# Will this change to a Trainium2 kernel pass its check?

The kernel runs 3 model parts in a row (tinyllama, hgrn, minicpm2) on the 8 cores of one Trainium2 chip. It is written with Tile and Bass and kept as a source tree under src/, which a build step joins into one file. The check builds it, runs it in the instruction-level simulator with the race detector on, and compares the outputs with a reference. The source before the change passes.

## The change

~~~diff
--- a/src/common/boxes.py
+++ b/src/common/boxes.py
@@ -27,9 +27,11 @@
         self.row_turn[c] += 1
         return box[:]
     def outputs(self):
+        flat = self.hidden(COUNT - 1)[0:BLOCK].rearrange("p r i t -> p (r i t)")
         n = CORES * 2 * P
-        flat = [self.hid[0:BLOCK, i * n : (i + 1) * n] for i in range(self.hid.shape[1] // n)]
-        return [x.rearrange("p (r f) -> p r f", r=CORES) for x in flat]
+        spare = self.wide[COUNT - 1][self.turn[COUNT - 1] % 2]
+        places = [flat[:, i : i + n] for i in range(0, flat.shape[1], n)] + [spare[0:BLOCK].rearrange("p r j t -> p (r j t)")]
+        return [x.rearrange("p (r f) -> p r f", r=CORES) for x in places]
     def spare(self, c):
         n = CORES * 2
         return self.hid[:, n * STARTS[c] : n * (STARTS[c] + WIDTHS[c])].rearrange("p (r j t) -> p r j t", r=CORES, j=2)
--- a/src/minicpm2/ffn.py
+++ b/src/minicpm2/ffn.py
@@ -16,7 +16,7 @@
     return [
         Load(w_down, strips(w_down[:, 0 : HID_TILES - 1, :], rows(src[0:full, :]), 3) + strips(w_down[SKIP:P, HID_TILES - 1, :], src[full:HID, :], 3)),
     ]
-def run(kit):
+def run(kit, meanwhile):
     nc = kit.nc
     gate, up = kit.kept.pop("m_w_gu")
     x1 = kit.kept["m_x1"]
@@ -40,6 +40,7 @@
     nc.scalar.activation(act[:], both[:, 0], ACT.Silu)
     nc.vector.tensor_mul(hid[:], act[:], both[:, 1])
     down(kit, kit.kept.pop("m_w_down"), hid)
+    meanwhile()
 def down(kit, w_down, hid):
     nc = kit.nc
     last, got = kit.take("m_last"), kit.boxes.next(0, B, KT)
--- a/src/schedule.py
+++ b/src/schedule.py
@@ -38,8 +38,7 @@
         with tc.manual_schedule(engines={PE, POOL}):
             first_loads(kit)
             first_layer(kit)
-            second_layer(kit)
-            third_layer(kit)
+            third_layer(kit, second_layer(kit))
 def first_loads(kit):
     push = kit.stream.push
     push(t_embed.loads(kit))
@@ -97,25 +96,20 @@
     t_ffn.close(kit, 1)
     h_enter.send(kit, 1)
     h_enter.send_sums(kit, 1)
-    h_oproj.run(kit, 0)
     push(m_ffn.loads(kit) + m_qkv.loads(kit) + m_oproj.loads(kit), after=project(kit, 1))
-    behind = h_ffn.gate_up(kit, 0)
-    behind.held = True
-    up = behind.steps()
-    steps.run(up[:2])
-    h_oproj.run(kit, 1)
-    behind.held = False
-    behind.send()
-    steps.run(up[2:])
-    ahead = h_ffn.gate_up(kit, 1)
-    up = ahead.steps()
+    for c in range(COUNT):
+        h_oproj.run(kit, c)
+    behind, ahead = (h_ffn.gate_up(kit, c) for c in range(COUNT))
+    steps.run(behind.steps()[:2])
     m_setup.blanks(kit)
-    steps.run(up)
-    with kit.tc.issue_after(ahead.made.ins):
+    steps.run(ahead.steps())
+    steps.run(behind.steps()[2:])
+    with kit.tc.issue_after(behind.made.ins):
         m_qkv.double(kit)
-    for c in range(COUNT):
-        steps.run(h_ffn.down(kit, c).steps())
+    rest = h_ffn.down(kit, 0).steps()
+    steps.run(h_ffn.down(kit, 1).steps())
     m_qkv.enter(kit)
+    return rest
 def project(kit, c):
     groups = h_project.steps(kit, c)
     first = groups[0]()
@@ -123,16 +117,15 @@
     steps.run(groups[1:])
     h_oproj.send(kit, c, after=kept)
     return first
-def third_layer(kit):
+def third_layer(kit, rest):
     done = Outputs(kit)
-    toks = [done.turn(c, kit.kept["h_y"][c]) for c in range(COUNT)]
     outputs.store_kept(kit, 0, kit.outs[0])
     kit.stream.push(m_cache.value_loads(kit) + m_ffn.down_loads(kit), after=m_qkv.run(kit))
     m_attention.scores(kit)
     m_attention.mix(kit)
-    mark = m_oproj.run(kit, meanwhile=lambda: outputs.store_kept(kit, 1, kit.outs[0]))
+    mark = m_oproj.run(kit, meanwhile=lambda: steps.run(rest))
     for c in range(COUNT):
-        done.store(c, toks[c], kit.outs[1], after=mark)
-    m_ffn.run(kit)
+        done.store(c, done.turn(c, kit.kept["h_y"][c]), kit.outs[1], after=mark)
+    m_ffn.run(kit, meanwhile=lambda: outputs.store_kept(kit, 1, kit.outs[0]))
     m_close.run(kit)
 
~~~

## Review

The change moves the second layer's half 0 down projection into the third layer's output projection and relocates the output staging in boxes.py. Which memory does Boxes hold in src/common/boxes.py?

~~~text
$ cat -n src/common/boxes.py | sed -n '1,80p'
1	from src.common.arena import Buf, each
2	from src.common.chunks import BLOCK, COUNT, STARTS, T, TOKENS, WIDTHS
3	from src.common.types import BF16, CORES, P
4	HID_TILES = 4
5	PLAN = [
6	    *[b for i in range(2) for b in each(f"box{i}", (P, CORES, 2, T), BF16, "start", "end")],
7	    *[b for i in range(2) for b in each(f"row_box{i}", (CORES, 2, T), BF16, "start", "end")],
8	    Buf("hid_box", (P, CORES * HID_TILES * TOKENS), BF16, "start", "end"),
9	]
10	class Boxes:
11	    def __init__(self, arena):
12	        self.wide = [[arena.take(f"box{i}{c}") for i in range(2)] for c in range(COUNT)]
13	        self.rows = [[arena.take(f"row_box{i}{c}") for i in range(2)] for c in range(COUNT)]
14	        self.hid = arena.take("hid_box")
15	        self.turn, self.row_turn = [0] * COUNT, [0] * COUNT
16	    def all(self):
17	        pairs = [box for kind in (self.wide, self.rows) for pair in kind for box in pair]
18	        return [box[:] for box in (*pairs, self.hid)]
19	    def next(self, c, width=None, parts=2):
20	        box = self.wide[c][self.turn[c] % 2]
21	        self.turn[c] += 1
22	        width = width or WIDTHS[c]
23	        flat = box[:].rearrange("p r j t -> p (r j t)")
24	        return flat[:, 0 : CORES * parts * width].rearrange("p (r j t) -> p r j t", r=CORES, j=parts)
25	    def next_row(self, c):
26	        box = self.rows[c][self.row_turn[c] % 2]
27	        self.row_turn[c] += 1
28	        return box[:]
29	    def outputs(self):
30	        n = CORES * 2 * P
31	        flat = [self.hid[0:BLOCK, i * n : (i + 1) * n] for i in range(self.hid.shape[1] // n)]
32	        return [x.rearrange("p (r f) -> p r f", r=CORES) for x in flat]
33	    def spare(self, c):
34	        n = CORES * 2
35	        return self.hid[:, n * STARTS[c] : n * (STARTS[c] + WIDTHS[c])].rearrange("p (r j t) -> p r j t", r=CORES, j=2)
36	    def hidden(self, c):
37	        n = CORES * HID_TILES
38	        return self.hid[:, n * STARTS[c] : n * (STARTS[c] + WIDTHS[c])].rearrange("p (r i t) -> p r i t", r=CORES, i=HID_TILES)
~~~

Boxes holds two wide boxes and two row boxes per chunk and one hid_box; outputs() cut all columns of hid_box into places and will now use hidden(COUNT - 1) plus the next wide box. Its buffers have stage names as lifetimes. How does src/common/arena.py turn these stages into offsets?

~~~text
$ cat -n src/common/arena.py | sed -n '1,80p'
1	from dataclasses import dataclass
2	from concourse import mybir
3	from src.common.chunks import BLOCK, COUNT, H, fill
4	from src.common.epochs import INDEX
5	ALIGN = 64
6	LIMIT = 212_736
7	SMALL = 1024
8	SEED = 7
9	@dataclass(frozen=True)
10	class Buf:
11	    name: str
12	    shape: tuple
13	    dtype: object
14	    born: str
15	    dies: str
16	    @property
17	    def bytes(self):
18	        n = mybir.dt.size(self.dtype)
19	        for extent in self.shape[1:]:
20	            n *= extent
21	        return -(-n // ALIGN) * ALIGN
22	    def meets(self, other):
23	        return INDEX[self.born] <= INDEX[other.dies] and INDEX[other.born] <= INDEX[self.dies]
24	def each(name, shape, dtype, born, dies):
25	    return [Buf(f"{name}{c}", fill(shape, c), dtype, born, dies) for c in range(COUNT)]
26	def split_col(name, born, dies):
27	    out = each(name, (BLOCK, H), mybir.dt.float32, born, dies)
28	    return out + [Buf(f"{name}{c}_split", fill((BLOCK, 2, H), c), mybir.dt.bfloat16, born, dies) for c in range(COUNT)]
29	def fit(order):
30	    at, top, placed = {}, 0, []
31	    for b in order:
32	        spot = 0
33	        for lo, hi in sorted((at[p.name], at[p.name] + p.bytes) for p in placed if p.meets(b)):
34	            if spot + b.bytes <= lo:
35	                break
36	            spot = max(spot, hi)
37	        at[b.name] = spot
38	        top = max(top, spot + b.bytes)
39	        placed.append(b)
40	    return at, top
41	def pack(bufs, rounds=600):
42	    order = sorted(bufs, key=lambda b: (b.bytes < SMALL, INDEX[b.born] - INDEX[b.dies], -b.bytes))
43	    large = sum(b.bytes >= SMALL for b in bufs)
44	    at, top = fit(order)
45	    seed = SEED
46	    for _ in range(rounds):
47	        if top <= LIMIT:
48	            break
49	        seed = (seed * 1103515245 + 12345) % 2**31
50	        i, j = seed // 7 % large, seed // 7919 % large
51	        trial = list(order)
52	        trial.insert(j, trial.pop(i))
53	        found = fit(trial)
54	        if found[1] <= top:
55	            order, (at, top) = trial, found
56	    assert top <= LIMIT, f"the plan needs {top} bytes a partition"
57	    return at
58	class Arena:
59	    def __init__(self, pool, bufs):
60	        self.pool, self.bufs, self.at = pool, {b.name: b for b in bufs}, pack(bufs)
61	        assert len(self.bufs) == len(bufs), "two buffers of one name"
62	    def take(self, name):
63	        b = self.bufs.pop(name)
64	        return self.pool.tile(list(b.shape), b.dtype, name=name, offset=self.at[name])
65	    def again(self, name):
66	        b = self.bufs[name]
67	        return self.pool.tile(list(b.shape), b.dtype, name=name, offset=self.at[name])
68	    def take_chunks(self, name, count):
69	        return [self.take(f"{name}{i}") for i in range(count)]
~~~

The change passes the remaining half 0 steps to m_oproj.run as meanwhile. At which point does src/minicpm2/oproj.py run meanwhile, and what does it return as mark?

~~~text
$ cat -n src/minicpm2/oproj.py | sed -n '1,60p'
1	from src.common.matmul import accumulate
2	from src.common.stream import whole
3	from src.common.types import ALU, CORES, P
4	from src.minicpm2.config import B, DEPTH, E, G, KT
5	def loads(kit):
6	    kit.kept["m_w_o"] = w = kit.take("m_w_o")
7	    return [whole(w, kit.ins["minicpm2_w_o"].rearrange("(g e) n -> e g n", e=E), 3)]
8	def run(kit, meanwhile):
9	    nc = kit.nc
10	    w, mix, part, got = kit.kept.pop("m_w_o"), kit.take("m_mix"), kit.take("m_part"), kit.boxes.next(0, B, KT)
11	    one = kit.bank("acc", [E, B * G])
12	    nc.tensor.matmul(one[:], kit.kept["m_mats"][1][:], kit.kept["m_halves"][:], start=True, stop=True)
13	    nc.vector.tensor_copy(mix[:].rearrange("e b g -> e (b g)"), one[:])
14	    ps = kit.bank("acc", [P, KT, B])
15	    for m in range(KT):
16	        accumulate(nc, ps[:, m, :], [(w[:, g, m * P : (m + 1) * P], mix[:, :, g]) for g in range(G)])
17	    nc.scalar.copy(part[:], ps[:])
18	    kit.line.gather(got, part[:])
19	    meanwhile()
20	    kit.kept["m_x1"] = x1 = kit.take("m_x1")
21	    return add_parts(kit, got, kit.kept["m_x"], x1[:])
22	def add_parts(kit, got, x, out):
23	    nc = kit.nc
24	    ps = kit.bank("acc", [P, KT, B])
25	    mark = accumulate(nc, ps[:].rearrange("p k b -> p (k b)"), [(kit.consts.ident[:], got[:, r].rearrange("p k b -> p (k b)")) for r in range(CORES)])
26	    nc.vector.scalar_tensor_tensor(out, ps[:], DEPTH, x, ALU.mult, ALU.add)
27	    return mark
~~~

m_oproj.run calls meanwhile at line 19 after its gather, so h_y0 is now completed inside it. What do enter, double and run in src/minicpm2/qkv.py do with h_y of both chunks?

~~~text
$ cat -n src/minicpm2/qkv.py | sed -n '1,80p'
1	from src.common import norms
2	from src.common.chunks import COUNT, WIDTHS
3	from src.common.matmul import accumulate
4	from src.common.stream import Load
5	from src.common.types import ACT, P
6	from src.common.weights import rows
7	from src.minicpm2.config import B, D, E, G, KT, OWNERS, PAIRS, PAST, SCALE
8	Q, K = G * 2 * E, 2 * E
9	def loads(kit):
10	    kit.kept["m_w_once"] = once = kit.take("m_w_once")
11	    q, k, v = (rows(kit.ins[f"minicpm2_w_{name}"]) for name in "qkv")
12	    n = G * E
13	    return [Load(once, ((once[:, :, 0:n], q), (once[:, :, n : n + E], k), (once[:, :, n + E :], v)))]
14	def double(kit):
15	    once, w = kit.kept.pop("m_w_once"), kit.take("m_w_qkv")
16	    heads = once[:, :, 0 : (G + 1) * E].rearrange("p k (g e) -> p k g e", e=E)
17	    twice = w[:, :, 0 : Q + K].rearrange("p k (g d e) -> p k g d e", g=G + 1, d=2)
18	    for d in range(2):
19	        kit.nc.vector.tensor_copy(twice[:, :, :, d, :], heads)
20	    kit.nc.vector.tensor_copy(w[:, :, Q + K :], once[:, :, (G + 1) * E :])
21	    kit.kept["m_w_qkv"] = w
22	def enter(kit):
23	    x = kit.boxes.next(COUNT - 1, B)
24	    last = kit.take("m_x_own")
25	    kit.nc.vector.tensor_copy(last[:], kit.kept["h_y"][COUNT - 1][:, :, WIDTHS[-1] - B :])
26	    kit.line.gather(x, last[:])
27	    kit.kept["m_x"] = x[:, 0:OWNERS].rearrange("p r j t -> p (r j) t")
28	def run(kit):
29	    nc = kit.nc
30	    x, w = kit.kept["m_x"], kit.kept.pop("m_w_qkv")
31	    rot = kit.kept["m_mats"][0]
32	    sq, xg, rstd, col = (kit.take(f"m_{name}") for name in ("sq", "xg", "rstd", "rstd_col"))
33	    nc.vector.tensor_mul(xg[:], x, kit.vectors.cols_of("m_g_a", KT).unsqueeze(2).to_broadcast([P, KT, B]))
34	    nc.scalar.activation(sq[:], x, ACT.Square)
35	    sums = kit.bank("tr", [B, 1])
36	    first = accumulate(nc, sums[:], [(sq[:, k, :], kit.consts.ones_col[:]) for k in range(KT)])
37	    norms.finish(kit, col[:], sums[:], 1.0 / D)
38	    halves = kit.take("m_rstd_split")
39	    norms.split(kit, col[:], halves)
40	    ps = kit.bank("acc", [P, G + 1, B])
41	    for g in range(G + 1):
42	        accumulate(nc, ps[:, g, :], [(w[:, k, g * P : (g + 1) * P], xg[:, k, :]) for k in range(KT)])
43	    norms.spread(kit, halves, rstd[:])
44	    raw, turned = kit.take("m_raw"), kit.bank("acc", [P, G + 1, B])
45	    nc.vector.tensor_mul(raw[:], ps[:], rstd[:].unsqueeze(1).to_broadcast([P, G + 1, B]))
46	    nc.tensor.matmul(turned[:], rot[:], raw[:], start=True, stop=True)
47	    place(kit, turned)
48	    values(kit, xg, w, col)
49	    return first
50	def place(kit, turned):
51	    nc, qb, kT = kit.nc, kit.kept["m_qb"], kit.kept["m_kT"]
52	    slots = qb[:].rearrange("p (i s) -> p i s", s=2 * G * (PAIRS + 1))
53	    for half in range(2):
54	        part = slice(E * half, E * half + E)
55	        src = turned[part].rearrange("p g (i d) -> p d i g", d=2)[:, half]
56	        nc.vector.tensor_scalar_mul(slots[part, :, G * half : G * half + G], src[:, :, 0:G], SCALE)
57	        nc.vector.tensor_copy(kT[part, :, PAST], src[:, :, G])
58	def values(kit, xg, w, col):
59	    nc = kit.nc
60	    v_new, v_rep = kit.take("m_v_new"), kit.take("m_v_rep")
61	    ps = kit.bank("acc", [B, E])
62	    accumulate(nc, ps[:], [(xg[:, k, :], w[:, k, Q + K :]) for k in range(KT)])
63	    nc.scalar.mul(v_new[:], ps[:].unsqueeze(1).to_broadcast([B, 2, E]), col[:])
64	    rep = kit.bank("acc", [v_rep.shape[0], P])
65	    nc.tensor.matmul(rep[:], kit.kept["m_mats"][2][:], v_new[:], start=True, stop=True)
66	    nc.scalar.copy(v_rep[:], rep[:])
67	    kit.kept["m_v_rep"] = v_rep
~~~

enter takes the last-chunk box before Outputs reads turn. Arena places buffers by INDEX of stages from src/common/epochs.py. In which order are the stages listed there, so that lifetimes of tiles read late by half 0 can be judged?

~~~text
$ grep -rnE . src/common/epochs.py
1:ORDER = (
2:    "start",
3:    "t_qkv",
4:    "t_attend",
5:    "t_mix",
6:    "t_ffn",
7:    "t_wave0",
8:    "t_wave1",
9:    "t_wave2",
10:    "t_wave3",
11:    "h_project",
12:    "h_mix",
13:    "h_ffn",
14:    "h_ffn1",
15:    "h_close",
16:    "m_qkv",
17:    "m_attend",
18:    "m_mix",
19:    "m_ffn",
20:    "m_close",
21:    "end",
22:)
23:INDEX = {name: i for i, name in enumerate(ORDER)}
~~~

Half 0 of the second layer now finishes inside m_oproj.run, reading h_w_down, h_x1 and writing h_y0. Until which stage does src/hgrn/plan.py keep these tiles?

~~~text
$ cat -n src/hgrn/plan.py | sed -n '1,70p'
1	from src.common import weights
2	from src.common.arena import Buf, each, split_col
3	from src.common.chunks import T, WIDEST
4	from src.common.types import BF16, CORES, F32, P
5	from src.hgrn.config import CH, CT, D, HID, HID_TILES, KT, OWN, PAD
6	SCRATCH = ("pre", "keep", "lose")
7	PLAN = [
8	    *weights.bufs("h_w_yuf", KT, 3 * CH + PAD, 1, "t_attend", "h_mix"),
9	    Buf("h_w_o", (CT, 2 * CORES, OWN), BF16, "t_attend", "h_ffn"),
10	    *weights.bufs("h_w_gate", KT, HID, 1, "t_attend", "h_ffn1"),
11	    *weights.bufs("h_w_up", KT, HID, 1, "t_attend", "h_ffn1"),
12	    *weights.bufs("h_w_down", CORES * len(HID_TILES), OWN, 1, "t_wave3", "h_close"),
13	    Buf("h_half_bias", (CT, 2), F32, "start", "h_mix"),
14	    *each("h_sq0", (P, 2, T), BF16, "t_wave0", "h_mix"),
15	    *each("h_ss0", (1, 2, T), BF16, "t_wave0", "h_mix"),
16	    *split_col("h_rstd0_col", "h_project", "h_mix"),
17	    *each("h_rstd0", (P, T), F32, "h_project", "h_mix"),
18	    *[Buf(f"h_{name}{m}", (CT, 3 if name == "pre" else 1, WIDEST), F32, "h_project", "h_mix") for m in range(2) for name in SCRATCH],
19	    *[b for m in range(2) for b in each(f"h_trail{m}_", (CT, 1, T), F32, "h_project", "h_mix")],
20	    *each("h_mixT", (CT, 2, T), BF16, "h_project", "h_mix"),
21	    *each("h_x1", (P, 2, T), F32, "h_mix", "h_close"),
22	    *each("h_sq", (P, 2, T), BF16, "h_mix", "h_ffn"),
23	    *each("h_gx", (P, 2, T), BF16, "h_mix", "h_ffn1"),
24	    *each("h_ss", (1, 2, T), BF16, "h_mix", "h_ffn1"),
25	    *split_col("h_rstd_col", "h_ffn", "h_ffn1"),
26	    *each("h_rstd", (P, T), F32, "h_ffn", "h_ffn1"),
27	    *each("h_hid", (P, len(HID_TILES), T), BF16, "h_ffn", "h_close"),
28	    *each("h_y", (P, 2, T), BF16, "h_ffn", "m_close"),
29	]
~~~

h_w_down and h_x1 die at h_close while their half 0 readers now run at m_mix. Third-layer tiles are taken while half 0 of the second layer is unfinished. Which stages does src/minicpm2/plan.py give them?

~~~text
$ cat -n src/minicpm2/plan.py | sed -n '1,80p'
1	from src.common import weights
2	from src.common.arena import Buf
3	from src.common.types import BF16, CORES, F32, P
4	from src.minicpm2.config import B, D, E, G, HEADS, HID, HID_TILES, KT, PAIRS, PAST, POS_TILES
5	ROW = PAST + 1
6	QKV = G * 2 * E + 2 * E + E
7	PLAN = [
8	    Buf("m_v_sb", (P, B, POS_TILES * E), BF16, "h_close", "m_attend"),
9	    Buf("m_kT", (P, PAIRS, ROW), BF16, "t_mix", "m_attend"),
10	    Buf("m_w_once", (P, KT, (G + 2) * E), BF16, "h_ffn", "h_ffn1"),
11	    Buf("m_w_qkv", (P, KT, QKV), BF16, "h_ffn1", "m_qkv"),
12	    Buf("m_w_o", (E, G, D), BF16, "h_ffn", "m_mix"),
13	    *weights.bufs("m_w_gate", KT, HID, 1, "h_mix", "m_ffn"),
14	    *weights.bufs("m_w_up", KT, HID, 1, "h_mix", "m_ffn"),
15	    Buf("m_w_down", (P, HID_TILES, D), BF16, "h_close", "m_ffn"),
16	    Buf("m_rot", (P, P), BF16, "start", "m_qkv"),
17	    Buf("m_pick", (P, E), BF16, "start", "m_mix"),
18	    Buf("m_spread", (B, HEADS), BF16, "start", "m_attend"),
19	    Buf("m_qb", (P, (PAIRS + 1) * HEADS), BF16, "h_ffn1", "m_attend"),
20	    Buf("m_x_own", (P, 2, B), BF16, "h_close", "m_qkv"),
21	    Buf("m_sq", (P, KT, B), BF16, "m_qkv", "m_ffn"),
22	    Buf("m_xg", (P, KT, B), BF16, "m_qkv", "m_qkv"),
23	    Buf("m_rstd_col", (B, 1), F32, "m_qkv", "m_qkv"),
24	    Buf("m_rstd_split", (B, 2, 1), BF16, "m_qkv", "m_qkv"),
25	    Buf("m_rstd", (P, B), F32, "m_qkv", "m_qkv"),
26	    Buf("m_raw", (P, G + 1, B), BF16, "m_qkv", "m_qkv"),
27	    Buf("m_v_new", (B, 2, E), BF16, "m_qkv", "m_attend"),
28	    Buf("m_v_rep", (HEADS, P), BF16, "m_qkv", "m_attend"),
29	    Buf("m_p", (HEADS, ROW), BF16, "m_attend", "m_attend"),
30	    Buf("m_top", (HEADS, 1), F32, "m_attend", "m_attend"),
31	    Buf("m_sum", (HEADS, 1), F32, "m_attend", "m_attend"),
32	    Buf("m_pT", (P, POS_TILES + 3, HEADS), BF16, "m_attend", "m_attend"),
33	    Buf("m_diag", (HEADS, 2, HEADS), BF16, "h_ffn1", "m_attend"),
34	    Buf("m_halves", (P, HEADS), BF16, "m_attend", "m_mix"),
35	    Buf("m_mix", (E, B, G), BF16, "m_mix", "m_mix"),
36	    Buf("m_part", (P, KT, B), BF16, "m_mix", "m_ffn"),
37	    Buf("m_x1", (P, KT, B), F32, "m_mix", "m_close"),
38	    Buf("m_gx", (P, KT, B), BF16, "m_ffn", "m_ffn"),
39	    Buf("m_sq2", (P, KT, B), BF16, "m_ffn", "m_ffn"),
40	    Buf("m_rstd2", (B, 1), F32, "m_ffn", "m_ffn"),
41	    Buf("m_rstd2_split", (B, 2, 1), BF16, "m_ffn", "m_ffn"),
42	    Buf("m_rstd_t", (P, B), F32, "m_ffn", "m_ffn"),
43	    Buf("m_both", (P, 2, HID_TILES, B), F32, "m_ffn", "m_ffn"),
44	    Buf("m_act", (P, HID_TILES, B), F32, "m_ffn", "m_ffn"),
45	    Buf("m_hid", (P, HID_TILES, B), BF16, "m_ffn", "m_ffn"),
46	    Buf("m_last", (P, KT, B), BF16, "m_ffn", "m_close"),
47	    Buf("m_y", (P, KT, B), BF16, "m_close", "end"),
48	    Buf("m_y_tok", (B, D), BF16, "m_close", "end"),
49	]
~~~

The sizes of m_p, m_pT and h_w_down depend on constants that were not shown. What are HEADS, PAST, POS_TILES, HID_TILES, KT and the other sizes in the config files?

~~~text
$ grep -rnE '^[A-Z_, 0-9]+ = ' src
src/minicpm2/config.py:2:B = 24
src/minicpm2/config.py:3:PAIRS = 12
src/minicpm2/config.py:4:D = 1536
src/minicpm2/config.py:5:KT = 12
src/minicpm2/config.py:6:G = 3
src/minicpm2/config.py:7:E = 64
src/minicpm2/config.py:8:PAST = 640
src/minicpm2/config.py:9:POS_TILES = 5
src/minicpm2/config.py:10:HEADS = B * G
src/minicpm2/config.py:11:HID = 480
src/minicpm2/config.py:12:HID_TILES = 4
src/minicpm2/config.py:13:SCALE = 0.125
src/minicpm2/config.py:14:DEPTH = 0.194
src/minicpm2/config.py:15:OWNERS = 6
src/minicpm2/config.py:16:SHARDS = {
src/minicpm2/plan.py:5:ROW = PAST + 1
src/minicpm2/plan.py:6:QKV = G * 2 * E + 2 * E + E
src/minicpm2/plan.py:7:PLAN = [
src/minicpm2/ffn.py:7:STARTS = [*range(0, (HID_TILES - 1) * P, P), HID - P]
src/minicpm2/ffn.py:8:SKIP = (HID_TILES - 1) * P - STARTS[-1]
src/minicpm2/cache.py:4:LOADS = 4
src/minicpm2/qkv.py:8:Q, K = G * 2 * E, 2 * E
src/common/outputs.py:4:PLAN = [
src/common/arena.py:5:ALIGN = 64
src/common/arena.py:6:LIMIT = 212_736
src/common/arena.py:7:SMALL = 1024
src/common/arena.py:8:SEED = 7
src/common/banks.py:2:BANK_BYTES = 2048
src/common/banks.py:3:RINGS = {"acc": (0, 1, 2, 3, 4, 5), "wide": (0, 2, 4), "tr": (6, 7)}
src/common/stream.py:3:RING = 24
src/common/stream.py:4:SYNC = mybir.DependencyInfo(mybir.DependencyClass.Sync, mybir.DependencyReason.DATA)
src/common/epochs.py:1:ORDER = (
src/common/epochs.py:23:INDEX = {name: i for i, name in enumerate(ORDER)}
src/common/consts.py:4:MASKED = -1.0e30
src/common/consts.py:5:PLAN = [
src/common/chunks.py:1:TOKENS = 384
src/common/chunks.py:2:WIDTHS = (256, 128)
src/common/chunks.py:3:STARTS = (0, 256)
src/common/chunks.py:4:COUNT = len(WIDTHS)
src/common/chunks.py:5:WIDEST = max(WIDTHS)
(93 lines in all)
~~~

Widths are 256 and 128, so hidden(1) yields two places of 2048 and the wide box one, and three places are enough. Constants and shared work tiles are also packed. Which buffers and numeric constants do the files of src/common define?

~~~text
$ grep -rnE 'Buf\(|each\(|split_col\(|def bufs|for .* in range\(parts|^(P|CORES)\b|P, CORES|PLAN|WORK|\.bufs' src/common
src/common/outputs.py:4:PLAN = [
src/common/outputs.py:5:    *each("y_tok", (BLOCK, H, 2 * P), BF16, "h_ffn1", "m_close"),
src/common/outputs.py:6:    *each("y_keep", (P, CORES, 2, T), BF16, "h_project", "m_ffn"),
src/common/outputs.py:7:    Buf("y_all", (BLOCK, max(BLOCKS), CORES * 2 * P), BF16, "h_close", "m_close"),
src/common/arena.py:24:def each(name, shape, dtype, born, dies):
src/common/arena.py:25:    return [Buf(f"{name}{c}", fill(shape, c), dtype, born, dies) for c in range(COUNT)]
src/common/arena.py:26:def split_col(name, born, dies):
src/common/arena.py:27:    out = each(name, (BLOCK, H), mybir.dt.float32, born, dies)
src/common/arena.py:28:    return out + [Buf(f"{name}{c}_split", fill((BLOCK, 2, H), c), mybir.dt.bfloat16, born, dies) for c in range(COUNT)]
src/common/arena.py:60:        self.pool, self.bufs, self.at = pool, {b.name: b for b in bufs}, pack(bufs)
src/common/arena.py:61:        assert len(self.bufs) == len(bufs), "two buffers of one name"
src/common/arena.py:63:        b = self.bufs.pop(name)
src/common/arena.py:66:        b = self.bufs[name]
src/common/consts.py:5:PLAN = [
src/common/consts.py:6:    Buf("ident", (P, P), BF16, "start", "end"),
src/common/consts.py:7:    Buf("mask", (P, P), BF16, "start", "t_attend"),
src/common/consts.py:8:    Buf("turn", (P, P), BF16, "start", "m_attend"),
src/common/consts.py:9:    Buf("ones_col", (P, 1), BF16, "start", "end"),
src/common/consts.py:10:    Buf("minus_half", (P, 1), F32, "start", "end"),
src/common/consts.py:11:    Buf("vec_rows", (P, P), BF16, "start", "t_mix"),
src/common/consts.py:12:    Buf("vecs", (P, P), F32, "start", "end"),
src/common/weights.py:5:    return [(n * i // parts, n * (i + 1) // parts) for i in range(parts)]
src/common/weights.py:8:def bufs(name, k, n, parts, born, dies, p=P):
src/common/weights.py:10:    return [Buf(f"{name}.{i}", (p, b - a, n), BF16, born, ends[i]) for i, (a, b) in enumerate(part_sizes(k, parts))]
src/common/weights.py:14:        self.tiles = tiles or [kit.take(f"{name}.{i}") for i in range(parts)]
src/common/boxes.py:5:PLAN = [
src/common/boxes.py:6:    *[b for i in range(2) for b in each(f"box{i}", (P, CORES, 2, T), BF16, "start", "end")],
src/common/boxes.py:7:    *[b for i in range(2) for b in each(f"row_box{i}", (CORES, 2, T), BF16, "start", "end")],
src/common/boxes.py:8:    Buf("hid_box", (P, CORES * HID_TILES * TOKENS), BF16, "start", "end"),
src/common/workspace.py:5:PLAN = [
src/common/workspace.py:6:    *[Buf(f"glu_both{i}", (P, 2, WIDEST), F32, "start", "end") for i in range(RING)],
src/common/workspace.py:7:    *[Buf(f"glu_act{i}", (P, WIDEST), F32, "start", "end") for i in range(RING)],
src/common/types.py:5:P = 128
src/common/types.py:6:CORES = 8
src/common/glu.py:12:        return [*[lambda n=n: self.wave(n, parts) for n in range(parts)], self.settle]
src/common/norms.py:32:        for i in range(parts):
src/common/norms.py:44:    for i in range(parts):
~~~

The plan sizes also need the constants of the hgrn config, which the capitals-only listing skipped or cut. What are OWN, KT, HID, CT, CH, PAD, D and the tile lists in src/hgrn?

~~~text
$ grep -rnE '^[A-Z_]+(, [A-Z_]+)* *= |^RING' src/hgrn/config.py
2:D = 1536
3:KT = 12
4:OWNERS = 6
5:OWN = 256
6:CH = 192
7:CT = 96
8:PAD = 128 - CT
9:HID = 512
10:HID_TILES = (0, 128, 256, 384)
11:SHIFT = 1.5
12:SHARDS = {
~~~

By first fit h_w_down seems above the third-layer tiles, given small workspace. The change also moves h_oproj.run(0) after project(1) and its pushes. Which tiles does src/hgrn/oproj.py read in run?

~~~text
$ cat -n src/hgrn/oproj.py | sed -n '1,50p'
1	from src.common import norms
2	from src.common.exchange import ROWS
3	from src.common.matmul import accumulate
4	from src.common.stream import Load
5	from src.common.types import ACT, ALU, CORES, P
6	from src.common.weights import rows
7	from src.hgrn.config import CT, D, OWN
8	def loads(kit):
9	    kit.kept["h_w_o"] = w = kit.take("h_w_o")
10	    src = kit.ins["hgrn_w_o"][:, kit.own_clipped(OWN, D)]
11	    return [Load(w, ((w[:], rows(src, CT)),))]
12	def send(kit, c, after):
13	    got = kit.boxes.next(c)[0:CT]
14	    kit.line.gather(got, kit.kept["h_mixT"][c][:], after=after)
15	    kit.kept.setdefault("h_mix_all", []).append(got)
16	def run(kit, c):
17	    nc = kit.nc
18	    w, mix, y = kit.kept["h_w_o"], kit.kept["h_mix_all"][c], kit.kept["t_y"][c]
19	    t = mix.shape[-1]
20	    ps = kit.bank("acc", [P, 2, t])
21	    x1, sq, gx, ss = (kit.take(f"h_{name}{c}") for name in ("x1", "sq", "gx", "ss"))
22	    for j in range(2):
23	        accumulate(nc, ps[:, j, :], [(w[:, 2 * r + i, j * P : (j + 1) * P], mix[:, r, i, :]) for r in range(CORES) for i in range(2)])
24	    for j in range(2):
25	        nc.vector.scalar_tensor_tensor(x1[:, j, :], ps[:, j, :], kit.vectors.col("h_b_o", j), y[:, j, :], ALU.add, ALU.add)
26	        nc.vector.tensor_scalar_mul(gx[:, j, :], x1[:, j, :], kit.vectors.col("h_g_m", j))
27	    nc.scalar.activation(sq[:], x1[:], ACT.Square)
28	    gx_all, ss_all = kit.boxes.next(c), kit.boxes.next_row(c)
29	    kit.line.gather(gx_all, gx[:])
30	    norms.square_sums(kit, [sq[:, j, :] for j in range(2)], ss[:])
31	    kit.line.gather(ss_all, ss[:], ROWS)
32	    kit.kept.setdefault("h_x1", []).append(x1)
33	    kit.kept.setdefault("h_feed", []).append((gx_all, ss_all))
~~~

h_oproj.run takes tiles born at h_mix and sends from them. The packing result depends on the count of workspace tiles: what is RING in src/common/workspace.py, and are there further buffers there?

~~~text
$ grep -rnE . src/common/workspace.py
1:from src.common.arena import Buf
2:from src.common.chunks import WIDEST
3:from src.common.types import F32, P
4:RING = 2
5:PLAN = [
6:    *[Buf(f"glu_both{i}", (P, 2, WIDEST), F32, "start", "end") for i in range(RING)],
7:    *[Buf(f"glu_act{i}", (P, WIDEST), F32, "start", "end") for i in range(RING)],
8:]
9:class Ring:
10:    def __init__(self, arena, *names):
11:        self.arena, self.names, self.turn = arena, names, 0
12:    def take(self):
13:        i = self.turn % RING
14:        self.turn += 1
15:        return [self.arena.again(f"{name}{i}") for name in self.names]
~~~

Those lines gave RING = 2 with no further workspace buffers. Bodies of m_setup, m_close, hgrn/project.py and hgrn/enter.py stay unread. Does the changed kernel pass the check?

## Verdict

1. The change finishes half 0 of the second layer inside m_oproj.run line 19, moves h_oproj.run(0) behind project(1), and stages outputs in hidden(1) and a chunk 1 box.
2. Lifetime weighs most: h_w_down and h_x1 die at h_close in hgrn/plan.py, yet are read at m_mix, so the hazard is an overlapping later tile. With RING = 2, first fit puts, counted above the permanent large buffers (57344), h_w_down at 100672 to 117056 and h_x1 half 0 at 117056 to 119104. m_p and m_pT lie at 36928 to 39424, m_x1 at 1024, and m_v_sb starts at 120128. The small tiles were not all placed; they likely fit lower. The plan likely stays below LIMIT, so no shuffle.
3. Output places: hidden(1) is 4096 wide, two places of 2048, and the box is the third. enter has advanced turn, so the spare box is h_feed[1], not m_x. Each core has read both by the end of down(1), then enter sends the last B columns of h_y1, and mark needs every core's later gather. hidden(0) is untouched.
4. Order: h_feed and h_y remain indexed 0, 1. Box turns are per chunk, unchanged.
5. The unread bodies of setup, close, project and enter stay open, weighed small. Likely passes.

Forecast: passes.

## The check

~~~text
tile_stack_tinyllama_hgrn_minicpm2.py: 47 modules, 1573 lines
Relative error of output 0 in the simulator: 4.787e-03
Relative error of output 1 in the simulator: 6.377e-03
Relative error of output 2 in the simulator: 6.126e-03
1 passed
~~~

## What the pass rests on

The changed kernel passed, which does not show why. The old outputs() began at column 0 of hid_box, which is hidden(0), and down(0) now reads hidden(0) inside m_oproj.run line 19, after the gather at line 18. Is the move of the output places to hidden(COUNT - 1) what keeps other cores' output writes off those late reads?

Two of the three output places lie in hidden(COUNT - 1), which every core has finished reading before its m_qkv.enter gather. With hidden(0) they would lie where down(0) reads after the core's own m_oproj gather is issued. A peer's output gather waits for the peer's mark, which needs this core's m_oproj gather but nothing after it. So the remote write and the down(0) matmul reads should be unordered.

~~~diff
--- a/src/common/boxes.py
+++ b/src/common/boxes.py
@@ -27,7 +27,7 @@
         self.row_turn[c] += 1
         return box[:]
     def outputs(self):
-        flat = self.hidden(COUNT - 1)[0:BLOCK].rearrange("p r i t -> p (r i t)")
+        flat = self.hidden(0)[0:BLOCK].rearrange("p r i t -> p (r i t)")
         n = CORES * 2 * P
         spare = self.wide[COUNT - 1][self.turn[COUNT - 1] % 2]
         places = [flat[:, i : i + n] for i in range(0, flat.shape[1], n)] + [spare[0:BLOCK].rearrange("p r j t -> p (r j t)")]
~~~

Data race: the race detector should raise RaceCondition on hid_box between an output gather of one core and the matmul reads of pair at src/common/glu.py line 90 on another core.

~~~text
tile_stack_tinyllama_hgrn_minicpm2.py: 47 modules, 1573 lines
E   concourse.bass_interp.WorkerRaceCondition: Worker process crashed during simulation: 1 (exit code 1), 2 (exit code 1), 3 (exit code 1), 4 (exit code 1), 5 (exit code 1), 6 (exit code 1), 7 (exit code 1), 8 (exit code 1)
E   Worker 1 raised bass_rust.RaceCondition: Multi-core race on hid_box_108: prior op issued by core 0, current op issued by core 6 (detected on core 0)
E   WRITE(hid_box_108) without proper synchronization with prior op READ(hid_box_108) which is core 0 PE instruction #3384, but this WRITE is only synchronized with core 0 PE instructions through #3308.
E   Prior Instruction I-2924 :  PE Matmult out=[dt.float32@acc141_2886_set+256:[[512, 128], [1, 256]]] in=[dt.bfloat16@hid_box_108_set+1536:[[12288, 128], [1, 256]], dt.bfloat16@h_w_down.0_1666_set+1664:[[8192, 128], [1, 128]]] start_tensor_calc=False stop_tensor_calc=False tile_size=(128, 128) tile_position=(0, 0) ldweights=False  layer=timed_kernel
E   Current Instruction I-2970 :  PL RemoteDMABroadcastHostgenTriggerAnt wait:S[Activation_88]>=94 out=[dt.bfloat16@hid_box_108_set:[[12288, 128], [1, 2048]]] in=[dt.bfloat16@y_tok0_2963_set:[[512, 128], [1, 256]]] contiguous_bytes=512 remote_sem=149 remote_sem_name=collective_24_88 local_sem_update=SyncUpdate(sync_type='semaphore', id=182, ant_name='DMAHOSTGEN1_88', update_mode='sem-add-imm', update_value=16, update_reg=None) src_stride_d=0 src_stride_i=262144 src_stride_j=0 dst_stride_s=512 dst_stride_i=262144 dst_stride_j=0 dim_i=128 dim_j=1 dst_shared=False cce=0 cce_dtype=0 replica_group_size=8 port_peer_only=False  layer=timed_kernel
E   Prior READ AP: PhysicalAccessPattern(ap=[[12288, 128], [1, 256]], offset=1536, dtype=dt.bfloat16, dynamic_ap_info=None, memref='hid_box_108', memsetref='hid_box_108_set', shape_register=None, bass_ap=None)
E   Current WRITE AP: PhysicalAccessPattern(ap=[[12288, 128], [1, 256]], offset=1536, dtype=dt.bfloat16, dynamic_ap_info=None, memref='hid_box_108', memsetref='hid_box_108_set', shape_register=None, bass_ap=None)
E   Shadow view of prior READ:2164
E   Shadow view of current WRITE:2164
E   Prior Instruction Traceback:
E     File "test_sim_stack_tinyllama_hgrn_minicpm2.py", line 1161, in test_tile_stack_tinyllama_hgrn_minicpm2
E       _rtest()
E     File "test_sim_stack_tinyllama_hgrn_minicpm2.py", line 867, in test_tile_stack_tinyllama_hgrn_minicpm2
E       _ret = tile_stack_tinyllama_hgrn_minicpm2_kernel(tc, ins, outs)
E     File "src/main.py:8, in tile_stack_tinyllama_hgrn_minicpm2_kernel
E       schedule__run(tc, ins, outs)
E     File "src/schedule.py:41, in schedule__run
E       schedule__third_layer(kit, schedule__second_layer(kit))
E     File "src/schedule.py:126, in schedule__third_layer
E       mark = minicpm2_oproj__run(kit, meanwhile=lambda: common_steps__run(rest))
E     File "src/minicpm2/oproj.py:19, in minicpm2_oproj__run
E       meanwhile()
E     File "src/schedule.py:126, in <lambda>
E       mark = minicpm2_oproj__run(kit, meanwhile=lambda: common_steps__run(rest))
E     File "src/common/steps.py:3, in common_steps__run
E       step()
E     File "src/common/glu.py:80, in <lambda>
E       return [*[lambda i=i: self.pair(i) for i in pairs], self.leave]
E     File "src/common/glu.py:90, in pair
E       done = nc.tensor.matmul(self.ps[:, j, :], lhsT, self.box[:, r, i, :], start=begin, stop=end, skip_group_check=True)
E   Current Instruction Traceback:
E     File "test_sim_stack_tinyllama_hgrn_minicpm2.py", line 1161, in test_tile_stack_tinyllama_hgrn_minicpm2
E       _rtest()
E     File "test_sim_stack_tinyllama_hgrn_minicpm2.py", line 867, in test_tile_stack_tinyllama_hgrn_minicpm2
E       _ret = tile_stack_tinyllama_hgrn_minicpm2_kernel(tc, ins, outs)
E     File "src/main.py:8, in tile_stack_tinyllama_hgrn_minicpm2_kernel
E       schedule__run(tc, ins, outs)
E     File "src/schedule.py:41, in schedule__run
E       schedule__third_layer(kit, schedule__second_layer(kit))
E     File "src/schedule.py:128, in schedule__third_layer
...
E       trigger = self.tc.nc.gpsimd.remote_dma_broadcast_einops(
E     File "concourse/bass.py", line 830, in remote_dma_broadcast_einops
E   (The other workers' errors are in this exception's `raised`, and on stderr.)
1 failed
~~~

## Why

In src/schedule.py, down(1) reads hidden(1) before m_qkv.enter, while down(0) reads hidden(0) inside m_oproj.run, after the gather at line 18 of src/minicpm2/oproj.py. A peer's output gather follows its mark, which needs that gather but not the later down(0). The changed kernel, with two output places in hidden(1) and one in a chunk 1 box, passed; with the places in hidden(0), the run raised RaceCondition on hid_box: core 6's output gather against core 0's down(0) matmul read #3384, synchronized with core 0's PE only through #3308. The runs do not isolate the third place, nor the placement of h_w_down and h_x1. Output places in hid_box whose last reads by the down projection came before m_qkv.enter held; places that down(0) still read after m_oproj's gather raced.

Read before the verdict: src/common/boxes.py:1-80, src/common/arena.py:1-80, src/minicpm2/oproj.py:1-60, src/minicpm2/qkv.py:1-80, src/hgrn/plan.py:1-70, src/minicpm2/plan.py:1-80, src/hgrn/oproj.py:1-50.
